# Will this change to a Trainium2 kernel pass its check?

The kernel runs 3 model parts in a row (internlm, longf, tinymoe) on the 8 cores of one Trainium2 chip. It is written with Tile and Bass and kept as a source tree under src/, which a build step joins into one file. The check builds it, runs it in the instruction-level simulator with the race detector on, and compares the outputs with a reference. The source before the change passes.

## The change

~~~diff
--- a/src/common/arena.py
+++ b/src/common/arena.py
@@ -9,16 +9,16 @@
 C = B + 38912
 LAST = C + 3 * PIECE
 assert LAST + 1152 <= 229344
-SLOTS = [A, B, A + PIECE, A + 2 * PIECE, R1 + 1664, R1 + 13952, C, B + PIECE, B + 2 * PIECE, R1 + 26240, C + PIECE, C + 2 * PIECE]
+SLOTS = [A, B, A + PIECE, A + 2 * PIECE, R1 + 1664, R1 + 13952, C, B + PIECE, B + 2 * PIECE, C + PIECE, C + 2 * PIECE, R1 + 26240]
 BANKS = {
     0: "x transposed (chunks 0..7); scores of units 6, 7 and 8; scores of longf units 12, 15; longf output, down and the sum of its parts; expert sum",
-    1: "x transposed (chunks 8..15); q/k transposed of tiles 3, 4; scores of unit 8; weights of unit 9; internlm output, the rest and tile 0; longf down; expert sum",
-    2: "q/k/v, even tiles; scores of unit 9; longf k of tile 0; weights of odd longf units; longf up; expert sum",
-    3: "q/k/v, odd tiles; scores of unit 9; longf q/v of tile 0; mix of odd longf units; longf up; gate, even",
-    4: "q/k transposed of tiles 0..2, weights of a unit transposed; x1 transposed; norms; up, even",
-    5: "scores, even units; internlm output for longf; longf k of tile 1; longf up; gate, odd; added slices",
-    6: "scores, odd units; internlm output for longf; longf q/v of tile 1; y0 turned back; longf down; up, odd",
-    7: "gates of the expert layer; mix of a unit; y0 of tile 0 turned back; longf down; rows of the expert layer (5 and 6 too); expert sum",
+    1: "x transposed (chunks 8..15); q/k transposed of tile 4; scores of unit 8; weights of unit 9; internlm output, the last tile for longf, tile 0 and the rest; longf down; expert sum",
+    2: "q/k/v, even tiles; scores of unit 9; longf k of the second tile; weights of odd longf units; longf up; y0 turned back; expert sum",
+    3: "q/k/v, odd tiles; internlm output for longf; scores of unit 9; longf q/v of the second tile; mix of odd longf units; longf up; y0 of tile 0 turned back; gate, even",
+    4: "q/k transposed of tiles 0..3, weights of a unit transposed; x1 transposed; norms; up, even",
+    5: "scores, even units; internlm output for longf; longf k of the first tile; longf up; gate, odd; added slices",
+    6: "scores, odd units; internlm output for longf; longf q/v of the first tile; longf down; up, odd",
+    7: "mix of a unit; gates of the expert layer; longf down; rows of the expert layer (5 and 6 too); expert sum",
 }
 class Places:
     def __init__(self, tensors):
--- a/src/internlm/deliver.py
+++ b/src/internlm/deliver.py
@@ -6,17 +6,18 @@
 def pe(k):
     pe, t, s = k.nc.tensor, k.t, k.s
     pe.wait_ge(s.yp, 2)
-    for n, (bank, rows, parts) in enumerate(((6, 128, [t.yT[:, j, b] for j in range(OWN) for b in range(BLOCKS)]), (7, FIRST, [t.yT0[:, b] for b in range(BLOCKS)]))):
+    pe.wait_ge(s.ge, 3)
+    for n, (bank, rows, parts) in enumerate(((2, 128, [t.yT[:, j, b] for j in range(OWN) for b in range(BLOCKS)]), (3, FIRST, [t.yT0[:, b] for b in range(BLOCKS)]))):
         for m, part in enumerate(parts):
             last = pe.transpose(k.bank16[bank][0:rows, 128 * m : 128 * m + 128], part, t.ident)
         last.then_inc(s.nt, 1)
 def act(k):
     a, t, s = k.nc.scalar, k.t, k.s
     a.wait_ge(s.nt, 1)
-    a.copy(t.yn.rearrange("t j n -> t (j n)"), k.bank16[6]).then_inc(s.nv, 1)
+    a.copy(t.yn.rearrange("t j n -> t (j n)"), k.bank16[2]).then_inc(s.nv, 1)
     a.wait_ge(s.x2s, X_OUT)
     a.wait_ge(s.nt, 2)
-    a.copy(t.yn0, k.bank16[7][0:FIRST, 0 : 128 * BLOCKS]).then_inc(s.nv, 1)
+    a.copy(t.yn0, k.bank16[3][0:FIRST, 0 : 128 * BLOCKS]).then_inc(s.nv, 1)
 def pool(k, ranks):
     g, t, s = k.nc.gpsimd, k.t, k.s
     for arm in g.switch_core_id(n=IDS):
--- a/src/longf/mlp.py
+++ b/src/longf/mlp.py
@@ -50,10 +50,11 @@
     if q == 0:
         if tile == 0:
             pe.wait_ge(s.xf, 1)
-            pe.wait_ge(s.ys, 2)
+            pe.wait_ge(s.ys, 3)
             k.stream.wait(pe, "bdown", "wd")
         else:
-            pe.wait_ge(s.nv, 2)
+            pe.wait_ge(s.me, FIRST_UNIT + UNITS)
+            pe.wait_ge(s.ex, FIRST_UNIT + UNITS)
         for lo, hi in parts:
             pe.matmul(y[:, lo:hi], t.quarter[32:33, :], t.rows[32:33, lo:hi], start=True, stop=False, skip_group_check=True)
     pe.wait_ge(s.ge, q + 1)
--- a/src/order/longf.py
+++ b/src/order/longf.py
@@ -25,44 +25,38 @@
 def pe(k):
     for u in (10, 11, 12):
         attend.scores_pe(k, u)
+    first.first_pe(k, 0, 1)
     attend.turn_pe(k, 10)
-    first.first_pe(k, 0, 1)
+    attend.scores_pe(k, 13)
     attend.turn_pe(k, 11)
     attend.mix_pe(k, 10)
+    attend.scores_pe(k, 14)
     first.first_pe(k, 1, 2)
     attend.turn_pe(k, 12)
     attend.mix_pe(k, 11)
-    first.first_pe(k, 2, 4)
+    attend.scores_pe(k, 15)
+    first.first_pe(k, 2, 3)
+    attend.turn_pe(k, 13)
     attend.mix_pe(k, 12)
-    for u in (13, 14, 15):
-        attend.scores_pe(k, u)
-    first.rest_begin_pe(k, False)
-    first.rest_pe(k, False, 2, 0, 4)
-    attend.turn_pe(k, 13)
-    first.rest_pe(k, False, 2, 4, 8)
+    first.first_pe(k, 3, 4)
     attend.turn_pe(k, 14)
     attend.mix_pe(k, 13)
-    first.rest_pe(k, False, 3, 0, 4)
     attend.turn_pe(k, 15)
     attend.mix_pe(k, 14)
-    first.rest_pe(k, False, 3, 4, 8)
     attend.mix_pe(k, 15)
 def act(k):
-    for step, u in zip("xxtxttxxtxtt", (10, 11, 10, 12, 11, 12, 13, 14, 13, 15, 14, 15)):
+    for step, u in zip("xxtxtxtxtxtt", (10, 11, 10, 12, 11, 13, 12, 14, 13, 15, 14, 15)):
         (attend.exp_act if step == "x" else attend.turned_act)(k, u)
 def dve(k):
     steps = {"m": attend.max_dve, "w": attend.weigh, "o": attend.mixed_dve}
-    for step, u in zip("mmwmwowoo", (10, 11, 10, 12, 11, 10, 12, 11, 12)):
+    for step, u in zip("mmwmwomwomwomwowoo", (10, 11, 10, 12, 11, 10, 13, 12, 11, 14, 13, 12, 15, 14, 13, 15, 14, 15)):
         steps[step](k, u)
     first.first_dve(k)
-    for step, u in zip("mmwmwowoo", (13, 14, 13, 15, 14, 13, 15, 14, 15)):
-        steps[step](k, u)
-    first.rest_dve(k, False)
     gates.diagonal_dve(k)
 def pool(k):
     for arm in k.nc.gpsimd.switch_core_id(n=IDS):
+        scatter.send(k, arm)
         gather.first_part(k, arm)
-        scatter.send(k, arm)
         gather.rest_part(k, arm)
 PROGRAMS = (sp, pool, pe, act, dve)
 
--- a/src/order/mlp.py
+++ b/src/order/mlp.py
@@ -14,18 +14,18 @@
     mplan.load_pieces(k, 6, 7)
     enter.sent_sp(k, (0, 1, 2))
 def pe(k):
+    output.begin_pe(k)
+    first.rest_begin_pe(k, False)
+    for b in (2, 3):
+        first.rest_pe(k, False, b, 0, 8)
+    gates.pe(k)
+    output.pe(k)
     first.rest_begin_pe(k, True)
-    first.rest_pe(k, True, 2, 0, 8)
-    gates.pe(k)
-    output.begin_pe(k)
-    first.rest_pe(k, True, 3, 0, 4)
-    output.pe(k)
-    first.rest_pe(k, True, 3, 4, 8)
     output.pair_pe(k)
-    warm.pe(k, 2, 5)
+    first.rest_pe(k, True, 2, 0, 4)
     mlp.turn_pe(k)
-    warm.pe(k, 4, 5)
-    deliver.pe(k)
+    first.rest_pe(k, True, 2, 4, 8)
+    first.rest_pe(k, True, 3, 0, 8)
     for q in range(3):
         mlp.up_pe(k, q)
     for tile in range(2):
@@ -40,12 +40,11 @@
         enter.pick_pe(k)
         enter.pair_pe(k)
         enter.spread_scale_pe(k)
-        warm.pe(k, 15, 5)
-    enter.idle_pe(k, 16, 5)
+    deliver.pe(k)
+    warm.pe(k, 8, 5)
 def act(k):
     output.act(k)
     k.nc.scalar.preload_act_table_set("gelu_apprx_tanh_and_others")
-    deliver.act(k)
     for q in range(3):
         mlp.gelu_act(k, q)
     k.nc.scalar.preload_act_table_set("natural_log_exp_and_others")
@@ -55,11 +54,13 @@
     for _ in enter.owners(k.nc.scalar):
         enter.squares_act(k)
         enter.rms_act(k)
+    deliver.act(k)
 def dve(k):
+    first.rest_dve(k, False)
     gates.dve(k)
     output.dve(k)
+    mlp.turned_dve(k)
     first.rest_dve(k, True)
-    mlp.turned_dve(k)
     output.rest_dve(k)
     for tile in range(2):
         parts.copy(k, tile, k.nc.vector)
@@ -70,11 +71,10 @@
         enter.scaled_dve(k)
 def pool(k):
     mlp.share_pool(k)
-    first.add_pool(k)
-    deliver.pool(k, range(4, 8))
     parts.pool(k, 0)
     parts.pool(k, 1)
+    first.add_pool(k)
     enter.pool(k)
-    deliver.pool(k, range(4))
+    deliver.pool(k, range(8))
 PROGRAMS = (sp, pool, pe, act, dve)
 
--- a/src/tinymoe/experts.py
+++ b/src/tinymoe/experts.py
@@ -7,7 +7,7 @@
     pe, t, s, j = k.nc.tensor, k.t, k.s, PIECES.index((kind, e))
     if j == 0:
         pe.wait_ge(s.hs, SOURCES)
-        pe.wait_ge(s.ge, 3)
+        pe.wait_ge(s.nv, 2)
     if e >= 2:
         pe.wait_ge(s.sl if kind == "gate" else s.hd, e - 1)
     w, acc = getattr(t, f"piece{j}"), rows(k, kind, e)
--- a/src/tinymoe/plan.py
+++ b/src/tinymoe/plan.py
@@ -24,7 +24,7 @@
     zone_a = [(s.tx, 2 * TILES), (s.sq, there(TILES - 1)), (s.acc, TILES)]
     units = [(s.pv, UNITS)]
     sends = [(s.nt, 2), (s.x1s, MIX_OUT), (s.x1ps, PART_OUT), (s.x2s, X_OUT)]
-    return [[(s.tx, 6), (s.sq, 9)], [], zone_a, zone_a, units, units, [(s.lo, 1)], [(s.oo, 3)], [(s.oo, 3)], sends, [(s.up, 3)], [(s.dn, 2), (s.yp, 2)]][j]
+    return [[(s.tx, 6), (s.sq, 9)], [], zone_a, zone_a, units, units, [(s.lo, 1)], [(s.oo, 3)], [(s.oo, 3)], [(s.up, 3)], [(s.dn, 2), (s.yp, 2)], sends][j]
 def small(k):
     parts = [(k.t.gt, k.ins["tinymoe_gates"][:]), (k.t.gm, k.ins["tinymoe_g_m"].rearrange("(p c) -> p c", c=CHUNKS))]
     return [(*k.stream.book(name, 1), *part) for name, part in zip(("gates", "gm"), parts)]
~~~

## Review

The change moves deliver, reorders the PE and DVE streams, swaps slots and alters waits. Which files make up src/, so that each side of the touched semaphores and banks can be found?

~~~text
$ wc -l src/*
    1 src/NAME
  206 src/build.py
   33 src/common/arena.py
   42 src/common/consts.py
   27 src/common/exchange.py
   28 src/common/layernorm.py
    5 src/common/matmul.py
    6 src/common/root.py
   22 src/common/routes.py
   63 src/common/softmax.py
   30 src/common/stream.py
    6 src/common/types.py
    9 src/common/warm.py
   44 src/internlm/attend.py
   25 src/internlm/config.py
   47 src/internlm/deliver.py
   27 src/internlm/gather.py
   23 src/internlm/heads.py
   29 src/internlm/norm.py
   72 src/internlm/output.py
   56 src/internlm/plan.py
   45 src/internlm/project.py
   23 src/internlm/turn.py
   38 src/longf/attend.py
   17 src/longf/config.py
   35 src/longf/finish.py
   27 src/longf/handover.py
   64 src/longf/mlp.py
   42 src/longf/output.py
   33 src/longf/parts.py
   44 src/longf/plan.py
   41 src/longf/project.py
   12 src/longf/scatter.py
   48 src/main.py
  271 src/order/attention.py
   36 src/order/experts.py
   67 src/order/longf.py
   79 src/order/mlp.py
   10 src/schedule.py
   12 src/tinymoe/config.py
   29 src/tinymoe/down.py
   76 src/tinymoe/enter.py
   38 src/tinymoe/experts.py
   21 src/tinymoe/gates.py
   49 src/tinymoe/plan.py
   51 src/tinymoe/reduce.py
 2009 total
~~~

The listing showed 46 entries; by the diff, order/mlp.py and order/longf.py hold the reordered engine streams. What do the unchanged lines of order/mlp.py put around the moved steps on each engine?

~~~text
$ cat -n src/order/mlp.py | sed -n '1,79p'
1	from src.common import warm
2	from src.internlm import deliver
3	from src.internlm import output as first
4	from src.longf import finish, mlp, output, parts, plan, scatter
5	from src.tinymoe import enter, gates
6	from src.tinymoe import plan as mplan
7	def sp(k):
8	    scatter.out_sp(k)
9	    plan.load_rows(k, "wd", 4, 6)
10	    mplan.load_pieces(k, 2, 3)
11	    mlp.out_sp(k)
12	    mplan.load_pieces(k, 3, 6)
13	    parts.out_sp(k)
14	    mplan.load_pieces(k, 6, 7)
15	    enter.sent_sp(k, (0, 1, 2))
16	def pe(k):
17	    first.rest_begin_pe(k, True)
18	    first.rest_pe(k, True, 2, 0, 8)
19	    gates.pe(k)
20	    output.begin_pe(k)
21	    first.rest_pe(k, True, 3, 0, 4)
22	    output.pe(k)
23	    first.rest_pe(k, True, 3, 4, 8)
24	    output.pair_pe(k)
25	    warm.pe(k, 2, 5)
26	    mlp.turn_pe(k)
27	    warm.pe(k, 4, 5)
28	    deliver.pe(k)
29	    for q in range(3):
30	        mlp.up_pe(k, q)
31	    for tile in range(2):
32	        for q in range(3):
33	            mlp.down_pe(k, tile, q)
34	    parts.begin_pe(k)
35	    warm.pe(k, 3, 5)
36	    parts.add_pe(k)
37	    finish.pe(k)
38	    for _ in enter.owners(k.nc.tensor):
39	        warm.pe(k, 4, 5)
40	        enter.pick_pe(k)
41	        enter.pair_pe(k)
42	        enter.spread_scale_pe(k)
43	        warm.pe(k, 15, 5)
44	    enter.idle_pe(k, 16, 5)
45	def act(k):
46	    output.act(k)
47	    k.nc.scalar.preload_act_table_set("gelu_apprx_tanh_and_others")
48	    deliver.act(k)
49	    for q in range(3):
50	        mlp.gelu_act(k, q)
51	    k.nc.scalar.preload_act_table_set("natural_log_exp_and_others")
52	    for tile in range(2):
53	        parts.copy(k, tile, k.nc.scalar)
54	    finish.act(k)
55	    for _ in enter.owners(k.nc.scalar):
56	        enter.squares_act(k)
57	        enter.rms_act(k)
58	def dve(k):
59	    gates.dve(k)
60	    output.dve(k)
61	    first.rest_dve(k, True)
62	    mlp.turned_dve(k)
63	    output.rest_dve(k)
64	    for tile in range(2):
65	        parts.copy(k, tile, k.nc.vector)
66	    finish.dve(k)
67	    for _ in enter.owners(k.nc.vector):
68	        enter.picked_dve(k)
69	        enter.scale_dve(k)
70	        enter.scaled_dve(k)
71	def pool(k):
72	    mlp.share_pool(k)
73	    first.add_pool(k)
74	    deliver.pool(k, range(4, 8))
75	    parts.pool(k, 0)
76	    parts.pool(k, 1)
77	    enter.pool(k)
78	    deliver.pool(k, range(4))
79	PROGRAMS = (sp, pool, pe, act, dve)
~~~

The deliver step was moved behind the enter steps. What else does internlm/deliver.py do on Pool and SP, and which banks and tiles does it read?

~~~text
$ cat -n src/internlm/deliver.py | sed -n '1,47p'
1	from src.common.exchange import send
2	from src.common.routes import CORES, EIGHT, IDS, rank, to_any
3	from src.internlm.config import BLOCKS, FIRST, MATES, MIX_OUT, OWN, PART_OUT, columns_of, tile_of
4	from src.longf.config import X_OUT
5	SENDS = 2 * (OWN + 1)
6	def pe(k):
7	    pe, t, s = k.nc.tensor, k.t, k.s
8	    pe.wait_ge(s.yp, 2)
9	    for n, (bank, rows, parts) in enumerate(((6, 128, [t.yT[:, j, b] for j in range(OWN) for b in range(BLOCKS)]), (7, FIRST, [t.yT0[:, b] for b in range(BLOCKS)]))):
10	        for m, part in enumerate(parts):
11	            last = pe.transpose(k.bank16[bank][0:rows, 128 * m : 128 * m + 128], part, t.ident)
12	        last.then_inc(s.nt, 1)
13	def act(k):
14	    a, t, s = k.nc.scalar, k.t, k.s
15	    a.wait_ge(s.nt, 1)
16	    a.copy(t.yn.rearrange("t j n -> t (j n)"), k.bank16[6]).then_inc(s.nv, 1)
17	    a.wait_ge(s.x2s, X_OUT)
18	    a.wait_ge(s.nt, 2)
19	    a.copy(t.yn0, k.bank16[7][0:FIRST, 0 : 128 * BLOCKS]).then_inc(s.nv, 1)
20	def pool(k, ranks):
21	    g, t, s = k.nc.gpsimd, k.t, k.s
22	    for arm in g.switch_core_id(n=IDS):
23	        me = rank(arm)
24	        if me not in ranks:
25	            continue
26	        die = me // MATES
27	        for lo, at, n in columns_of(me):
28	            for j in range(OWN):
29	                row = 128 * tile_of(die, j)
30	                g.wait_ge(s.nv, 1)
31	                send(g, to_any(arm, 0), t.y0[row : row + 128, lo : lo + n], t.yn[:, j, at : at + n], s.y0r, s.y0s)
32	            g.wait_ge(s.nv, 2)
33	            send(g, to_any(arm, 0), t.y0[FIRST * die : FIRST * die + FIRST, lo : lo + n], t.yn0[:, at : at + n], s.y0r, s.y0s)
34	def arrived_sp(k):
35	    sp, s = k.nc.sync, k.s
36	    sp.wait_ge(s.x1s, MIX_OUT)
37	    sp.wait_ge(s.x1ps, PART_OUT)
38	    sp.wait_ge(s.y0s, EIGHT * SENDS)
39	    for arm in sp.switch_core_id(n=IDS):
40	        if rank(arm) == 0:
41	            sp.wait_ge(s.y0r, EIGHT * CORES * SENDS)
42	    sp.clobber_nop([sp.lower_ap(k.t.y0)])
43	    sp.nop().then_inc(s.y0d, 1)
44	def rest_sp(k):
45	    for arm in k.nc.sync.switch_core_id(n=IDS):
46	        if rank(arm) == 0:
47	            k.nc.sync.wait_ge(k.s.pa, 2)
~~~

The wait of mlp.down_pe on tile 1 changes from nv 2 to me and ex, and deliver.pe now waits on ge 3. Which banks, tiles and counts do the lines of longf/mlp.py use around them?

~~~text
$ cat -n src/longf/mlp.py | sed -n '1,64p'
1	from src.common.exchange import send_all
2	from src.common.matmul import accumulate
3	from src.common.routes import IDS, order, rank
4	from src.common.types import ACT
5	from src.longf.config import CHUNKS, FIRST_UNIT, HALF, HIDDEN, MATES, UNITS, X1_IN
6	ROWS = (2, 3, 5)
7	def turn_pe(k):
8	    pe, s = k.nc.tensor, k.s
9	    pe.wait_ge(s.te, FIRST_UNIT + UNITS)
10	    pe.wait_ge(s.xb, 1)
11	    for c in range(3):
12	        last = pe.transpose(k.bank16[4][:, 128 * c : 128 * c + 128], k.t.x1b[:, 128 * c : 128 * c + 128], k.t.ident)
13	    last.then_inc(s.xt, 1)
14	def turned_dve(k):
15	    k.nc.vector.wait_ge(k.s.xt, 1)
16	    k.nc.vector.tensor_copy(k.t.x1T.rearrange("p c h t -> p (c h t)"), k.bank16[4][:, 0:HALF]).then_inc(k.s.xv, 1)
17	def share_pool(k):
18	    g, t, s = k.nc.gpsimd, k.t, k.s
19	    for arm in g.switch_core_id(n=IDS):
20	        g.wait_ge(s.xv, 1)
21	        me = rank(arm)
22	        own = (t.xg[:, me % MATES].rearrange("p c h t -> p (c h t)"), t.x1T.rearrange("p c h t -> p (c h t)"), 0)
23	        send_all(g, arm, {peer: [own] for peer in order(me)[::2]}, s.x4r, s.x4s)
24	def out_sp(k):
25	    k.nc.sync.wait_ge(k.s.xv, 1)
26	def up_pe(k, q):
27	    pe, t, s, acc = k.nc.tensor, k.t, k.s, k.bank[ROWS[q]]
28	    if q == 0:
29	        k.stream.wait(pe, "bup", "wu")
30	        pe.wait_ge(s.me, FIRST_UNIT + UNITS)
31	    for f in range(2):
32	        lo = 128 * (2 * q + f)
33	        ones = t.ones[0:1, :].unsqueeze(1).to_broadcast([1, 2, 128])
34	        pe.matmul(acc[:, 256 * f : 256 * f + 256], t.rows[0:1, lo : lo + 128], ones, start=f == 0, stop=False, skip_group_check=True)
35	    if q == 0:
36	        pe.wait_ge(s.x4r, X1_IN)
37	    for f in range(2):
38	        lo = 128 * (2 * q + f)
39	        pairs = ((t.wu[:, c, lo : lo + 128], t.xg[:, :, c % 3, c // 3]) for c in range(CHUNKS))
40	        last = accumulate(pe, acc[:, 256 * f : 256 * f + 256], pairs, new=False)
41	    last.then_inc(s.up, 1)
42	def gelu_act(k, q):
43	    k.nc.scalar.wait_ge(k.s.up, q + 1)
44	    k.nc.scalar.activation(k.t.hid[:, 2 * q : 2 * q + 2].rearrange("p f t -> p (f t)"), k.bank[ROWS[q]], ACT.Gelu_apprx_tanh).then_inc(k.s.ge, 1)
45	def output_of(k, tile):
46	    return k.every[:, 6 * tile : 6 * tile + 2].rearrange("p b n -> p (b n)")[:, 0:768]
47	def down_pe(k, tile, q):
48	    pe, t, s, y = k.nc.tensor, k.t, k.s, output_of(k, tile)
49	    parts = ((0, 512), (512, 768))
50	    if q == 0:
51	        if tile == 0:
52	            pe.wait_ge(s.xf, 1)
53	            pe.wait_ge(s.ys, 2)
54	            k.stream.wait(pe, "bdown", "wd")
55	        else:
56	            pe.wait_ge(s.nv, 2)
57	        for lo, hi in parts:
58	            pe.matmul(y[:, lo:hi], t.quarter[32:33, :], t.rows[32:33, lo:hi], start=True, stop=False, skip_group_check=True)
59	    pe.wait_ge(s.ge, q + 1)
60	    for f in (2 * q, 2 * q + 1):
61	        for lo, hi in parts:
62	            last = pe.matmul(y[:, lo:hi], t.hid[:, f, 128 * tile : 128 * tile + 128], t.wd[:, f, lo:hi], start=False, stop=f == HIDDEN - 1, skip_group_check=True)
63	    if q == 2:
64	        last.then_inc(s.dn, 1)
~~~

The lines showed down tile 0 behind xf, ys and wd, and up behind wu, me and x4r. The slots in common/arena.py and their frees in tinymoe/plan.py were changed by position. How does it map a piece number to a slot and to its free waits?

~~~text
$ cat -n src/tinymoe/plan.py | sed -n '1,49p'
1	from src.common.arena import LAST, R1, R2, R4, SLOTS
2	from src.common.stream import SHORT
3	from src.common.types import BF, F32
4	from src.internlm.config import MIX_OUT, PART_OUT, TILES, UNITS
5	from src.internlm.norm import there
6	from src.longf.config import X_OUT
7	from src.tinymoe.config import CHUNKS, PIECES
8	PLACES = {
9	    "h": (R1 + 41600, (128, 3, 12, 32), BF), "y2": (R2 + 28288, (96, 1536), BF), "part": (R2 + 3712, (128, 12, 96), BF),
10	    "sg": (R2 + 19072, (128, 2, 4, 96), F32), "hid3": (R2 + 12928, (128, 2, 4, 96), BF),
11	    "got": (R4, (128, 8, 96), BF), "goth": (R4 + 1536, (64, 8, 96), BF), "gm": (R4 + 6400, (128, 12), BF), "gt": (R4 + 6432, (96, 5), BF),
12	    "gtf": (R4 + 6464, (96, 5), F32), "gb": (R4 + 6496, (128, 5, 96), F32), "xn": (R4 + 8416, (128, 384), BF), "hown": (R4 + 9184, (64, 12, 32), BF), "hx": (R2 + 32128, (64, 3, 12, 32), BF),
13	    "tb": (R4 + 9952, (96, 192), BF), "onesf": (LAST, (64, 64), F32), "pickr": (LAST + 256, (64, 32), F32), "picked": (LAST + 384, (64, 12, 32), BF), "diag": (R2 + 19072, (96, 5, 96), BF),
14	    **{f"piece{j}": (SLOTS[j % len(SLOTS)], (128, 4, 1536) if kind == "down" else (128, 12, 512), BF) for j, (kind, _) in enumerate(PIECES)},
15	}
16	LOCAL = "gp gq rq xs hp hw hr hs mg mu sl sb hd dw yy pd pa sm su".split()
17	REMOTE = [*(f"x5r{r}" for r in range(3)), "x6r0", "x6r1", "x7r"]
18	SENT = ["x5s", "x6s", "x7s"]
19	EARLY = 9
20	def room(k, j):
21	    s = k.s
22	    if j >= len(SLOTS):
23	        return [(s.mg, 1), (s.mu, 1), (s.mg, 2)][j - len(SLOTS) : j - len(SLOTS) + 1]
24	    zone_a = [(s.tx, 2 * TILES), (s.sq, there(TILES - 1)), (s.acc, TILES)]
25	    units = [(s.pv, UNITS)]
26	    sends = [(s.nt, 2), (s.x1s, MIX_OUT), (s.x1ps, PART_OUT), (s.x2s, X_OUT)]
27	    return [[(s.tx, 6), (s.sq, 9)], [], zone_a, zone_a, units, units, [(s.lo, 1)], [(s.oo, 3)], [(s.oo, 3)], sends, [(s.up, 3)], [(s.dn, 2), (s.yp, 2)]][j]
28	def small(k):
29	    parts = [(k.t.gt, k.ins["tinymoe_gates"][:]), (k.t.gm, k.ins["tinymoe_g_m"].rearrange("(p c) -> p c", c=CHUNKS))]
30	    return [(*k.stream.book(name, 1), *part) for name, part in zip(("gates", "gm"), parts)]
31	def parts_of(k, j):
32	    kind, e = PIECES[j]
33	    dst, src = getattr(k.t, f"piece{j}"), k.ins["tinymoe_w_" + kind][e]
34	    if kind == "down":
35	        src, step = src.rearrange("(f p) n -> p f n", p=128), 1
36	    else:
37	        src, step = src.rearrange("(p c) n -> p c n", c=CHUNKS), 2 if j < EARLY else 4
38	    return [(dst[:, c : c + step], src[:, c : c + step]) for c in range(0, dst.shape[1], step)]
39	def load_parts(k, j, lo, hi):
40	    name, parts = f"piece{j}", parts_of(k, j)
41	    if lo == 0:
42	        for sem, value in room(k, j):
43	            k.nc.sync.wait_ge(sem, value)
44	        k.stream.book(name, len(parts))
45	    for n, part in list(zip(k.stream.numbers[name], parts))[lo:hi]:
46	        k.stream.start(n, *part, SHORT if j < EARLY else None)
47	def load_pieces(k, lo, hi):
48	    for j in range(lo, hi):
49	        load_parts(k, j, 0, CHUNKS)
~~~

The late reads of yT and yT0 need their addresses. Where does internlm/plan.py place them, and which tiles lie at R1 + 26240?

~~~text
$ cat -n src/internlm/plan.py | sed -n '1,56p'
1	from src.common.arena import A, B, C, PIECE, R1, R4
2	from src.common.routes import IDS, rank
3	from src.common.types import BF, F32
4	from src.internlm.config import CHUNKS, FIRST, HEAD_CHUNKS, MATES, OWN, TILES, columns_of, tile_of
5	W = B + PIECE
6	PLACES = {
7	    "gain": (R1, (128, 16), BF), "cs": (R1 + 32, (128, 2, 5, 64), BF), "ssq": (R1 + 1312, (128, 8), F32), "rms": (R1 + 1344, (128, 8), F32),
8	    "lnv": (R1 + 1376, (128, 8), F32), "stat": (R1 + 1408, (128, 16, 4), F32), "rot": (R1 + 1664, (128, 2, 4, 3, 64), F32),
9	    "qk": (R1 + 7808, (128, 2, 3, 128), BF), "qkT": (R1 + 9344, (128, 3, 640), BF), "v": (R1 + 13184, (128, 5, 128), BF), "hT": (R1 + 14464, (128, 2, 16, 128), BF),
10	    "p": (R1 + 22656, (128, 2, 640), BF), "pn": (R1 + 25216, (128, 2, 640), BF), "pT": (R1 + 27776, (128, 2, 640), BF),
11	    "mine": (R1 + 30336, (128, 5, 256), BF), "xo": (R1 + 32896, (128, 2, 512), BF), "xo0": (R1 + 34944, (64, 512), BF),
12	    "yT": (R1 + 36992, (128, 2, 4, 128), BF), "yT0": (R1 + 39040, (128, 4, 64), BF), "yn": (R1 + 39552, (128, 2, 512), BF), "yn0": (R1 + 38528, (64, 512), BF),
13	    "junk": (R4, (128, 2048), BF),
14	    "x": (A, (128, 5, 2048), BF), "wq": (A + 20480, (128, 16, 256), BF), "wk": (A + 28672, (128, 16, 128), BF), "wv": (A + 32768, (128, 16, 128), BF),
15	    "wo": (W, (128, 8, 512), BF), "mixT": (W + 8192, (128, 5, 4, 2, 128), BF),
16	    "pf": (B + 3 * PIECE, (128, 2, 4, 128), BF), "pr": (R4 + 4096, (128, 2, 4, 128), BF), "pf0": (R1 + 35968, (128, 4, 64), BF), "pr0": (R1 + 36480, (128, 4, 64), BF),
17	    "own": (C + 34560, (128, 2, 2, 128), F32), "own0": (R1 + 26240, (128, 4, 64), F32),
18	}
19	LOCAL = "idl con sq tx xe acc rp ra ve kt ke sc mx ex rc nm nw pt te pv me pp pc ob yb0 oo ys yp nt nv".split()
20	REMOTE = [*(f"x1t{n}" for n in range(5)), *(f"x1p{n}" for n in range(4)), "y0r"]
21	SENT = ["x1s", "x1ps", "y0s"]
22	def rows_of_x(k, i):
23	    return k.t.x[:, i], k.ins["internlm_x"][128 * i : 128 * i + 128, :]
24	def load(k):
25	    t, ins, load = k.t, k.ins, k.stream.load
26	    by_chunk = lambda n: ins["internlm_" + n].rearrange("(p c) n -> p c n", c=CHUNKS)
27	    half = lambda dst, n, h: (dst[:, 8 * h : 8 * h + 8], by_chunk(n)[:, 8 * h : 8 * h + 8])
28	    load("x0", rows_of_x(k, 0))
29	    load("gain", (t.gain, ins["internlm_g_a"].rearrange("(p c) -> p c", c=CHUNKS)))
30	    numbers = {w: k.stream.book(w, 2) for w in ("wk", "wv")}
31	    for h in range(2):
32	        for w in ("wk", "wv"):
33	            k.stream.start(numbers[w][h], *half(getattr(t, w), "w_" + w[1], h))
34	        if h == 0:
35	            load("x1", rows_of_x(k, 1))
36	    load("wq", half(t.wq, "w_q", 0), half(t.wq, "w_q", 1))
37	    load("x2", rows_of_x(k, 2))
38	    by_tile = lambda n: ins["internlm_" + n].rearrange("(i p) e -> p i e", p=128)
39	    load("turn", (t.cs[:, 0], by_tile("cos")), (t.cs[:, 1], by_tile("sin")))
40	def load_more(k):
41	    for i in range(3, TILES):
42	        k.stream.load(f"x{i}", rows_of_x(k, i))
43	def load_output(k):
44	    t, x = k.t, k.ins["internlm_x"]
45	    numbers = k.stream.book("xo", 4), k.stream.book("wo", 4)
46	    for arm in k.nc.sync.switch_core_id(n=IDS):
47	        die = rank(arm) // MATES
48	        rows = x[128 * tile_of(die, 0) : 128 * tile_of(die, OWN)].rearrange("(j p) n -> p j n", j=OWN)
49	        w = k.ins["internlm_w_o"].rearrange("(d c p) n -> d p c n", c=HEAD_CHUNKS, p=128)[die]
50	        own, own0, weights = [], [], []
51	        for lo, to, n in columns_of(rank(arm)):
52	            own.append((t.xo[:, :, to : to + n], rows[:, :, lo : lo + n]))
53	            own0.append((t.xo0[:, to : to + n], x[FIRST * die : FIRST * die + FIRST, lo : lo + n]))
54	            weights += [(t.wo[:, c : c + 4, to : to + n], w[:, c : c + 4, lo : lo + n]) for c in range(0, HEAD_CHUNKS, 4)]
55	        for j, part in zip((*numbers[0], *numbers[1]), (*own, *own0, *weights)):
56	            k.stream.start(j, *part)
~~~

The two plan.py listings gave room and places: pieces 9 to 11 keep matching waits. Deliver now runs after the enter steps on PE, ACT and Pool: which banks, tiles and semaphores does tinymoe/enter.py use?

~~~text
$ cat -n src/tinymoe/enter.py | sed -n '1,76p'
1	from src.common import root, warm
2	from src.common.consts import REP
3	from src.common.exchange import send_all
4	from src.common.routes import IDS, NEAR, order, rank
5	from src.common.types import ACT, ALU
6	from src.tinymoe.config import CHUNKS, HALF, ROWS, ROWS_IN, SOURCES
7	def owners(engine):
8	    for arm in engine.switch_core_id(n=IDS):
9	        if rank(arm) < SOURCES:
10	            yield arm
11	def idle_pe(k, count, bank):
12	    for arm in k.nc.tensor.switch_core_id(n=IDS):
13	        warm.pe(k, 0 if rank(arm) < SOURCES else count, bank)
14	def squares_act(k):
15	    k.nc.scalar.wait_ge(k.s.yb, 1)
16	    k.nc.scalar.activation(k.t.xn, k.t.y1b, ACT.Square, accum_out=k.t.ln[:, 4:5]).then_inc(k.s.rq, 1)
17	def pair_pe(k):
18	    k.nc.tensor.wait_ge(k.s.rq, 1)
19	    k.nc.tensor.wait_ge(k.s.yb, 1)
20	    k.nc.tensor.matmul(k.bank[4][:, 388:389], k.t.pair, k.t.ln[:, 4:5], start=True, stop=True).then_inc(k.s.rq, 1)
21	def rms_act(k):
22	    t, rq = k.t, k.s.rq
23	    k.nc.scalar.wait_ge(rq, 2)
24	    root.act(k, rq, 2, k.bank[4][:, 388:389], t.ln[:, 5:6], t.ln[:, 6:7], 1.0 / HALF, t.eps6)
25	def pick_pe(k):
26	    pe, t = k.nc.tensor, k.t
27	    pe.wait_ge(k.s.dd, 2)
28	    pe.wait_ge(k.s.yb, 1)
29	    columns = t.y1b.rearrange("r (q c) -> r c q", c=CHUNKS)
30	    for c in range(CHUNKS):
31	        for h in range(2):
32	            out = k.bank[7][32 * h : 32 * h + 32, ROWS * c : ROWS * c + ROWS]
33	            last = pe.matmul(out, columns[:, c], t.pick[:, ROWS * h : ROWS * h + ROWS], start=True, stop=True, skip_group_check=True)
34	    last.then_inc(k.s.hp, 1)
35	def scale_dve(k):
36	    k.nc.vector.wait_ge(k.s.rq, 4)
37	    k.nc.vector.tensor_scalar(k.t.pickr, k.t.pick[0:64, 0:ROWS], k.t.ln[0:64, 6:7], None, ALU.mult).then_inc(k.s.xs, 1)
38	def scales(k):
39	    return k.bank[4][0:64, 392 : 392 + ROWS]
40	def spread_scale_pe(k):
41	    k.nc.tensor.wait_ge(k.s.xs, 1)
42	    k.nc.tensor.matmul(scales(k), k.t.onesf, k.t.pickr, start=True, stop=True).then_inc(k.s.hp, 1)
43	    k.nc.tensor.wait_ge(k.s.hw, 2)
44	def picked_dve(k):
45	    k.nc.vector.wait_ge(k.s.hp, 1)
46	    k.nc.vector.tensor_copy(k.t.picked.rearrange("p c t -> p (c t)"), k.bank[7][0:64, 0 : ROWS * CHUNKS]).then_inc(k.s.hw, 1)
47	def scaled_dve(k):
48	    k.nc.vector.wait_ge(k.s.hw, 1)
49	    k.nc.vector.wait_ge(k.s.hp, 2)
50	    k.nc.vector.tensor_tensor(k.t.hown, k.t.picked, scales(k).unsqueeze(1).to_broadcast([64, CHUNKS, ROWS]), ALU.mult).then_inc(k.s.hw, 1)
51	def sent_sp(k, cores):
52	    for arm in k.nc.sync.switch_core_id(n=IDS):
53	        if rank(arm) in cores:
54	            k.nc.sync.wait_ge(k.s.hw, 2)
55	def pool(k):
56	    g, t, s = k.nc.gpsimd, k.t, k.s
57	    for arm in g.switch_core_id(n=IDS):
58	        if rank(arm) < SOURCES:
59	            g.wait_ge(s.hw, 2)
60	            send_all(g, arm, {peer: [(t.hx[:, rank(arm)], t.hown, 0)] for peer in order(rank(arm))}, getattr(s, f"x5r{rank(arm)}"), s.x5s, NEAR)
61	def spread_pe(k):
62	    pe, t, s = k.nc.tensor, k.t, k.s
63	    pe.wait_ge(s.con, REP)
64	    pe.wait_ge(s.ge, 3)
65	    pe.wait_ge(s.dc, 2)
66	    pe.wait_ge(s.dd, 2)
67	    for r in range(SOURCES):
68	        pe.wait_ge(getattr(s, f"x5r{r}"), ROWS_IN)
69	        pe.matmul(k.bank[5 + r][:, 0 : ROWS * CHUNKS], t.rep[0:64, :], t.hx[:, r], start=True, stop=True).then_inc(s.hr, 1)
70	def gain_dve(k):
71	    dve, t = k.nc.vector, k.t
72	    k.stream.wait(dve, "gm")
73	    for r in range(SOURCES):
74	        dve.wait_ge(k.s.hr, r + 1)
75	        rows = k.bank[5 + r][:, 0 : ROWS * CHUNKS].rearrange("p (c t) -> p c t", c=CHUNKS)
76	        dve.tensor_tensor(t.h[:, r], rows, t.gm.unsqueeze(2).to_broadcast([128, CHUNKS, ROWS]), ALU.mult).then_inc(k.s.hs, 1)
~~~

What does order/experts.py run after order/mlp.py on each engine, and where do the waits on late piece slots and on delivery stand?

~~~text
$ cat -n src/order/experts.py | sed -n '1,36p'
1	from src.common import warm
2	from src.internlm import deliver
3	from src.longf import finish
4	from src.tinymoe import down, enter, experts, plan, reduce
5	def sp(k):
6	    plan.load_pieces(k, 7, 15)
7	def pe(k):
8	    enter.spread_pe(k)
9	    warm.pe(k, 2, 2)
10	    for e in range(5):
11	        experts.pe(k, "gate", e)
12	        experts.pe(k, "up", e)
13	        if e:
14	            down.pe(k, e - 1)
15	    down.pe(k, 4)
16	    warm.pe(k, 7, 3)
17	    reduce.sum_pe(k)
18	def act(k):
19	    k.nc.scalar.preload_act_table_set("silu_and_others")
20	    for e in range(5):
21	        experts.silu_act(k, e)
22	    for n in (1, 3):
23	        reduce.copy(k, n, k.nc.scalar)
24	def dve(k):
25	    enter.gain_dve(k)
26	    for e in range(5):
27	        experts.hidden_dve(k, e)
28	    for n in (0, 2):
29	        reduce.copy(k, n, k.nc.vector)
30	    reduce.sum_dve(k)
31	def pool(k):
32	    finish.pool(k)
33	    reduce.scatter_pool(k)
34	    reduce.finish_pool(k)
35	PROGRAMS = (sp, pool, pe, act, dve)
36	ARRIVAL, LAST = (deliver.arrived_sp,), (deliver.rest_sp, finish.arrived_sp)
~~~

The first expert group now waits on nv 2 instead of ge 3: which banks does tinymoe/experts.py write and in what order?

~~~text
$ cat -n src/tinymoe/experts.py | sed -n '1,38p'
1	from src.common.types import ACT, ALU
2	from src.tinymoe.config import BLOCKS, CHUNKS, PIECES, SOURCES, TOKENS
3	BANK = {"gate": (3, 5), "up": (4, 6)}
4	def rows(k, kind, e):
5	    return k.bank[BANK[kind][e % 2]][:, 0 : BLOCKS * TOKENS]
6	def pe(k, kind, e):
7	    pe, t, s, j = k.nc.tensor, k.t, k.s, PIECES.index((kind, e))
8	    if j == 0:
9	        pe.wait_ge(s.hs, SOURCES)
10	        pe.wait_ge(s.ge, 3)
11	    if e >= 2:
12	        pe.wait_ge(s.sl if kind == "gate" else s.hd, e - 1)
13	    w, acc = getattr(t, f"piece{j}"), rows(k, kind, e)
14	    parts = len(k.stream.numbers[f"piece{j}"])
15	    for n in range(parts):
16	        k.stream.wait_part(pe, f"piece{j}", n)
17	        for f in range(BLOCKS):
18	            for c in range(CHUNKS // parts * n, CHUNKS // parts * (n + 1)):
19	                y = acc[:, TOKENS * f : TOKENS * f + TOKENS]
20	                last = pe.matmul(y, w[:, c, 128 * f : 128 * f + 128], t.h[:, :, c], start=f == c == 0, stop=c == CHUNKS - 1, skip_group_check=True)
21	    last.then_inc(s.mg if kind == "gate" else s.mu, 1)
22	def silu_act(k, e):
23	    a, s = k.nc.scalar, k.s
24	    if e >= 2:
25	        a.wait_ge(s.hd, e - 1)
26	    a.wait_ge(s.mg, e + 1)
27	    a.activation(k.t.sg[:, e % 2].rearrange("p f t -> p (f t)"), rows(k, "gate", e), ACT.Silu).then_inc(s.sl, 1)
28	def hidden_dve(k, e):
29	    dve, t, s = k.nc.vector, k.t, k.s
30	    dve.wait_ge(s.sl, e + 1)
31	    gate = t.gb[:, e].unsqueeze(1).to_broadcast([128, BLOCKS, TOKENS])
32	    dve.tensor_tensor(t.sg[:, e % 2], t.sg[:, e % 2], gate, ALU.mult).then_inc(s.sb, 1)
33	    if e >= 2:
34	        dve.wait_ge(s.dw, e - 1)
35	    dve.wait_ge(s.sb, e + 1)
36	    dve.wait_ge(s.mu, e + 1)
37	    up = rows(k, "up", e).rearrange("p (f t) -> p f t", f=BLOCKS)
38	    dve.tensor_tensor(t.hid3[:, e % 2], t.sg[:, e % 2], up, ALU.mult).then_inc(s.hd, 1)
~~~

deliver.pe now fills bank 2 after ge 3, and order/experts.py runs warm.pe(k, 2, 2) after enter.spread_pe, ahead of the new nv 2 wait. Does common/warm.py write the bank given third, and does it wait on anything?

~~~text
$ cat -n src/common/warm.py | sed -n '1,9p'
1	def ones_pe(k, count, bank):
2	    k.nc.tensor.wait_ge(k.s.con, 1)
3	    rows = k.t.ones.unsqueeze(1).to_broadcast([128, 4, 128])
4	    for _ in range(count):
5	        k.nc.tensor.matmul(k.bank[bank], k.t.ones, rows, start=True, stop=True)
6	def pe(k, count, bank):
7	    rows = k.t.ident.unsqueeze(1).to_broadcast([128, 4, 128])
8	    for _ in range(count):
9	        k.nc.tensor.matmul(k.bank[bank], k.t.ident, rows, start=True, stop=True)
~~~

The lines of common/warm.py show that pe writes the whole named bank with start=True and waits on nothing. Bank 2 is thus at risk against the ACT copy to yn. The waits on nv in src/ must be known in full, as an unseen one could order warm.pe in bank 2: which lines name nv as a semaphore?

~~~text
$ grep -rnE '\bnv\b' src
src/internlm/plan.py:19:LOCAL = "idl con sq tx xe acc rp ra ve kt ke sc mx ex rc nm nw pt te pv me pp pc ob yb0 oo ys yp nt nv".split()
src/internlm/deliver.py:16:    a.copy(t.yn.rearrange("t j n -> t (j n)"), k.bank16[6]).then_inc(s.nv, 1)
src/internlm/deliver.py:19:    a.copy(t.yn0, k.bank16[7][0:FIRST, 0 : 128 * BLOCKS]).then_inc(s.nv, 1)
src/internlm/deliver.py:30:                g.wait_ge(s.nv, 1)
src/internlm/deliver.py:32:            g.wait_ge(s.nv, 2)
src/longf/mlp.py:56:            pe.wait_ge(s.nv, 2)
~~~

The lines on nv show one wait on PE, longf/mlp.py line 56, which the change takes out; the new one in experts.pe comes after warm.pe in bank 2. x5r reaches spread_pe just before it: which lines of src/ increment or wait on x5r, hx or ROWS_IN, and could one of them follow the ACT copies of deliver?

~~~text
$ grep -rnE 'x5r|\bhx\b|ROWS_IN|x5s' src
src/tinymoe/reduce.py:43:            g.wait_ge(s.x5s, ROWS_OUT)
src/tinymoe/config.py:9:ROWS_IN, ROWS_OUT = 2, 8 * 2
src/tinymoe/plan.py:12:    "gtf": (R4 + 6464, (96, 5), F32), "gb": (R4 + 6496, (128, 5, 96), F32), "xn": (R4 + 8416, (128, 384), BF), "hown": (R4 + 9184, (64, 12, 32), BF), "hx": (R2 + 32128, (64, 3, 12, 32), BF),
src/tinymoe/plan.py:17:REMOTE = [*(f"x5r{r}" for r in range(3)), "x6r0", "x6r1", "x7r"]
src/tinymoe/plan.py:18:SENT = ["x5s", "x6s", "x7s"]
src/tinymoe/enter.py:6:from src.tinymoe.config import CHUNKS, HALF, ROWS, ROWS_IN, SOURCES
src/tinymoe/enter.py:60:            send_all(g, arm, {peer: [(t.hx[:, rank(arm)], t.hown, 0)] for peer in order(rank(arm))}, getattr(s, f"x5r{rank(arm)}"), s.x5s, NEAR)
src/tinymoe/enter.py:68:        pe.wait_ge(getattr(s, f"x5r{r}"), ROWS_IN)
src/tinymoe/enter.py:69:        pe.matmul(k.bank[5 + r][:, 0 : ROWS * CHUNKS], t.rep[0:64, :], t.hx[:, r], start=True, stop=True).then_inc(s.hr, 1)
~~~

The last grep showed x5r sent in enter.py line 60, ahead of deliver on Pool, and awaited at line 68; neither line follows nv. Does the check report PE in warm.py against the ACT copy in deliver.py?

## Verdict

1. The change moves deliver behind the enter steps and its transposes from banks 6 and 7 to 2 and 3. deliver.pe waits on ge 3, so the gelu reads of 2 and 3 are over.
2. Memory: slot and wait move together. C + PIECE waits on up 3; C + 2 * PIECE on dn 2 and yp 2; R1 + 26240 on nt 2. yn0 overlaps yT and yT0, but its copy follows nt 2.
3. Still guarded: bank 3 for gate 0, by nv 2 in experts.pe.
4. Firing: order/experts.py line 9 runs warm.pe(k, 2, 2) between spread_pe and that wait. warm.py line 9 writes all of bank 2 without a wait. ACT copies bank 2 to yn after nt 1. spread_pe waits on con, ge, dc, dd and x5r; x5r is sent before deliver.pool, and nv is not among its causes. Nothing orders PE's write after ACT's read, where the old code had y0 in banks 6 and 7. This weighs most: a data race on bank 2.

Forecast: data race.

## The check

~~~text
tile_stack_internlm_longf_tinymoe.py: 44 modules, 1844 lines
E   concourse.bass_interp.WorkerRaceCondition: Worker process crashed during simulation: 1 (exit code 1), 2 (exit code 1), 3 (exit code 1), 4 (exit code 1)
E   Worker 1 raised bass_rust.PsumBankConflict: PSUM bank conflict (core 0): PE WRITE(banks) and the earlier Activation READ(banks) both use PSUM bank 2, partitions 0-31, and nothing orders them: the earlier instruction is Activation instruction #82 and engine PE is only synchronized with Activation instructions through #81. Two engines may not access one 2048-byte PSUM bank within the same 32-partition quadrant at the same time, reads included and whether or not their bytes overlap (here partitions 0-127 on Activation and 0-127 on PE): the bank is one single-ported RAM per partition and the hardware does not arbitrate. On trn2 the NEFF runs to completion and NRT reports TRAINIUM_NC_ERROR_TYPE_PSUM_COLLISION (NRT_EXEC_COMPLETED_WITH_ERR, code 1004), a colliding read can return corrupted data and a colliding Activation or DVE write is mostly dropped; measured for every pairing of a PE write, an Activation read or write and a DVE read or write in one block, clean across quadrants and across banks. Order the two with a semaphore wait, or put them on different banks. (neuron-cc's schedul
E   Prior Instruction I-52653 : ACT TensorCopy wait:S[nt]>=1 out=[dt.bfloat16@timed_kernel/yn_126_set:[[1024, 128], [1, 1024]]] in=[dt.bfloat16@banks_set+2048:[[8192, 128], [1, 1024]]]  update:S[nv]++1 layer=timed_kernel
E   Current Instruction I-56125 :  PE Matmult out=[dt.float32@banks_set+1024:[[4096, 128], [1, 512]]] in=[dt.bfloat16@timed_kernel/ident_94_set:[[128, 128], [0, 4], [1, 128]], dt.bfloat16@timed_kernel/ident_94_set:[[128, 128], [1, 128]]] start_tensor_calc=True stop_tensor_calc=True tile_size=(128, 128) tile_position=(0, 0)  layer=timed_kernel
E   Prior READ AP: PhysicalAccessPattern(ap=[[8192, 128], [1, 1024]], offset=2048, dtype=dt.bfloat16, dynamic_ap_info=None, memref='banks', memsetref='banks_set', shape_register=None, bass_ap=None)
E   Current WRITE AP: PhysicalAccessPattern(ap=[[4096, 128], [1, 512]], offset=1024, dtype=dt.float32, dynamic_ap_info=None, memref='banks', memsetref='banks_set', shape_register=None, bass_ap=None)
E   Prior Instruction Traceback:
E     File "test_sim_stack_internlm_longf_tinymoe.py", line 1161, in test_tile_stack_internlm_longf_tinymoe
E       _rtest()
E     File "test_sim_stack_internlm_longf_tinymoe.py", line 867, in test_tile_stack_internlm_longf_tinymoe
E       _ret = tile_stack_internlm_longf_tinymoe_kernel(tc, ins, outs)
E     File "src/main.py:45, in tile_stack_internlm_longf_tinymoe_kernel
E       section(k, name, programs, begun and getattr(k.s, begun), {n: getattr(k.s, sem) for n, sem in outputs.items()})
E     File "src/main.py:25, in section
E       program(k)
E     File "src/order/mlp.py:57, in order_mlp__act
E       internlm_deliver__act(k)
E     File "src/internlm/deliver.py:17, in internlm_deliver__act
E       a.copy(t.yn.rearrange("t j n -> t (j n)"), k.bank16[2]).then_inc(s.nv, 1)
E   Current Instruction Traceback:
E     File "test_sim_stack_internlm_longf_tinymoe.py", line 1161, in test_tile_stack_internlm_longf_tinymoe
E       _rtest()
E     File "test_sim_stack_internlm_longf_tinymoe.py", line 867, in test_tile_stack_internlm_longf_tinymoe
E       _ret = tile_stack_internlm_longf_tinymoe_kernel(tc, ins, outs)
E     File "src/main.py:45, in tile_stack_internlm_longf_tinymoe_kernel
E       section(k, name, programs, begun and getattr(k.s, begun), {n: getattr(k.s, sem) for n, sem in outputs.items()})
E     File "src/main.py:25, in section
E       program(k)
E     File "src/order/experts.py:9, in order_experts__pe
E       common_warm__pe(k, 2, 2)
E     File "src/common/warm.py:9, in common_warm__pe
E       k.nc.tensor.matmul(k.bank[bank], k.t.ident, rows, start=True, stop=True)
E   (The other workers' errors are in this exception's `raised`, and on stderr.)
1 failed
~~~

## Finding the cause

The check names PE's warm matmul in bank 2 at order/experts.py line 9 against the ACT copy to yn, as traced. Four workers crashed, so a second cause is possible. Which messages of the other workers stand in check.log?

~~~text
$ grep -rnE 'PsumBankConflict|RaceCondition|Error:|SemaphoreRace|raised' check.log
238:E   concourse.bass_interp.WorkerRaceCondition: Worker process crashed during simulation: 1 (exit code 1), 2 (exit code 1), 3 (exit code 1), 4 (exit code 1)
239:E   Worker 1 raised bass_rust.PsumBankConflict: PSUM bank conflict (core 0): PE WRITE(banks) and the earlier Activation READ(banks) both use PSUM bank 2, partitions 0-31, and nothing orders them: the earlier instruction is Activation instruction #82 and engine PE is only synchronized with Activation instructions th
275:E   (The other workers' errors are in this exception's `raised`, and on stderr.)
~~~

The lines found give worker 1's message alone. Another bank may serve warm.pe in order/experts.py; by output_of in longf/mlp.py, down tile 0 writes banks 0 and 1. Which lines of src/ address bank 1, or the banks through every or bank16?

~~~text
$ grep -rnE 'bank(16)?\[|\bevery\b|_bank\(|summed\(' src
src/tinymoe/gates.py:17:    pe.matmul(k.bank[7][:, 0 : EXPERTS * TOKENS], t.ones[0:TOKENS, :], t.diag.rearrange("t e u -> t (e u)"), start=True, stop=True).then_inc(s.gq, 1)
src/tinymoe/gates.py:21:    dve.tensor_copy(t.gb.rearrange("p e t -> p (e t)"), k.bank[7][:, 0 : EXPERTS * TOKENS]).then_inc(s.gp, 1)
src/tinymoe/down.py:4:    return k.bank[BANK[g]][:, 0 : 3 * TOKENS]
src/tinymoe/experts.py:5:    return k.bank[BANK[kind][e % 2]][:, 0 : BLOCKS * TOKENS]
src/tinymoe/reduce.py:21:    pe, t, y = k.nc.tensor, k.t, k.bank[5][0:TOKENS, 0:SLICE]
src/tinymoe/reduce.py:31:    k.nc.vector.tensor_copy(k.t.tb, k.bank[5][0:TOKENS, 0:SLICE]).then_inc(k.s.su, 1)
src/tinymoe/reduce.py:32:    k.nc.vector.tensor_copy(k.t.y2[:, 0:SLICE], k.bank[5][0:TOKENS, 0:SLICE]).then_inc(k.s.su, 1)
src/tinymoe/enter.py:20:    k.nc.tensor.matmul(k.bank[4][:, 388:389], k.t.pair, k.t.ln[:, 4:5], start=True, stop=True).then_inc(k.s.rq, 1)
src/tinymoe/enter.py:24:    root.act(k, rq, 2, k.bank[4][:, 388:389], t.ln[:, 5:6], t.ln[:, 6:7], 1.0 / HALF, t.eps6)
src/tinymoe/enter.py:32:            out = k.bank[7][32 * h : 32 * h + 32, ROWS * c : ROWS * c + ROWS]
src/tinymoe/enter.py:39:    return k.bank[4][0:64, 392 : 392 + ROWS]
src/tinymoe/enter.py:46:    k.nc.vector.tensor_copy(k.t.picked.rearrange("p c t -> p (c t)"), k.bank[7][0:64, 0 : ROWS * CHUNKS]).then_inc(k.s.hw, 1)
src/tinymoe/enter.py:69:        pe.matmul(k.bank[5 + r][:, 0 : ROWS * CHUNKS], t.rep[0:64, :], t.hx[:, r], start=True, stop=True).then_inc(s.hr, 1)
src/tinymoe/enter.py:75:        rows = k.bank[5 + r][:, 0 : ROWS * CHUNKS].rearrange("p (c t) -> p c t", c=CHUNKS)
src/main.py:27:            done[begun, 1] = [k.every, *(k.t.tensors[n] for n in sorted(k.t.used - set(outputs)))]
src/main.py:34:    k.bank, k.bank16, k.every = arena.banks(nc)
src/internlm/turn.py:13:            last = pe.transpose(k.bank16[b][:, 128 * c : 128 * c + 128], chunks[:, 8 * b + c], t.ident)
src/internlm/turn.py:23:    dve.tensor_tensor(t.hT[:, i % 2, 8 * b : 8 * b + 8], k.bank16[b].rearrange("p (c t) -> p c t", c=8), gain, ALU.mult).then_inc(k.s.xe, 1)
src/internlm/output.py:13:        out = k.bank[bank][:, 128 * b : 128 * b + 128]
src/internlm/output.py:22:    k.nc.tensor.matmul(k.bank[bank][:, 0:256], k.t.ident, part, start=False, stop=True, skip_group_check=True).then_inc(k.s.ob, 1)
src/internlm/output.py:25:    k.nc.vector.tensor_copy(k.t.pf[:, j, 0:2].rearrange("p b t -> p (b t)"), k.bank[bank][:, 0:256]).then_inc(k.s.pc, 1)
src/internlm/output.py:28:    k.nc.vector.tensor_copy(k.t.yT[:, j, 0:2].rearrange("p b t -> p (b t)"), k.bank[bank][:, 0:256]).then_inc(k.s.yb0, 1)
src/internlm/output.py:30:    pe, t, s, y = k.nc.tensor, k.t, k.s, k.bank[1].rearrange("p (b t) -> p b t", b=BLOCKS)
src/internlm/output.py:41:    return k.bank[1][:, 256 * (b - 2) : 256 * (b - 1)]
src/internlm/output.py:57:    dve, t, y = k.nc.vector, k.t, k.bank[1].rearrange("p (b t) -> p b t", b=BLOCKS)
src/internlm/output.py:62:    dve, t, rest = k.nc.vector, k.t, k.bank[1].rearrange("p (b j t) -> p j b t", b=2, j=OWN)
src/internlm/project.py:7:    pe, t, acc = k.nc.tensor, k.t, k.bank[2 + i % 2]
src/internlm/project.py:29:    heads = k.bank[2 + i % 2][:, 0:384].rearrange("t (h e) -> t h e", h=3)
src/internlm/project.py:45:    a.activation(t.v[:, i], k.bank[2 + i % 2][:, 384:512], ACT.Copy, scale=t.rms[:, i : i + 1]).then_inc(k.s.ve, 1)
src/internlm/attend.py:6:        return i, g, 128, k.bank[0][:, 128 * g : 128 * g + 128], k.bank16[4]
src/internlm/attend.py:8:        return i, g, 128 * (i + 1), k.bank[5 + g], k.bank16[4]
src/internlm/attend.py:9:    two = k.every[:, 0:2] if g == 0 else k.every[:, 2:4]
src/internlm/attend.py:10:    return i, g, 640, two.rearrange("p b n -> p (b n)"), k.bank16[1 if g else 4]
src/internlm/attend.py:41:    softmax.mix_pe(k, u, k.bank[7][:, 0:128], [k.t.v[:, j] for j in range(i + 1)], free)
src/internlm/attend.py:44:    softmax.mixed(k, u, k.bank[7][:, 0:128], k.t.mine[:, i, 128 * g : 128 * g + 128], k.nc.vector)
src/internlm/deliver.py:12:            last = pe.transpose(k.bank16[bank][0:rows, 128 * m : 128 * m + 128], part, t.ident)
src/internlm/deliver.py:17:    a.copy(t.yn.rearrange("t j n -> t (j n)"), k.bank16[2]).then_inc(s.nv, 1)
src/internlm/deliver.py:20:    a.copy(t.yn0, k.bank16[3][0:FIRST, 0 : 128 * BLOCKS]).then_inc(s.nv, 1)
src/internlm/heads.py:5:    return k.bank16[4 if i < LAST else 1][:, 0:384].rearrange("e (h t) -> e h t", h=3)
src/common/warm.py:5:        k.nc.tensor.matmul(k.bank[bank], k.t.ones, rows, start=True, stop=True)
(73 lines in all)
~~~

The expert down step follows warm.pe on PE: which banks and waits do the lines of tinymoe/down.py use, so that a warm in bank 1 ahead of them is judged?

~~~text
$ cat -n src/tinymoe/down.py | sed -n '1,29p'
1	from src.tinymoe.config import BLOCKS, EXPERTS, GROUPS, PIECES, TOKENS
2	BANK = (0, 1, 2, 7)
3	def group(k, g):
4	    return k.bank[BANK[g]][:, 0 : 3 * TOKENS]
5	def block(k, b):
6	    return group(k, b // 3)[:, TOKENS * (b % 3) : TOKENS * (b % 3) + TOKENS]
7	def pe(k, e):
8	    pe, t, s, j = k.nc.tensor, k.t, k.s, PIECES.index(("down", e))
9	    if e == 0:
10	        pe.wait_ge(s.dc, 1)
11	        pe.wait_ge(s.dd, 2)
12	        for b in range(3 * len(GROUPS)):
13	            h, lo = b % 6 // 3, 128 * (b % 3)
14	            pe.matmul(block(k, b), t.y1b[:, lo : lo + 128], t.place[:, TOKENS * h : TOKENS * h + TOKENS], start=b % 3 == 0, stop=False, skip_group_check=True)
15	    pe.wait_ge(s.hd, e + 1)
16	    ends = e == EXPERTS - 1
17	    steps = [((f,), range(3 * len(GROUPS))) for f in range(BLOCKS // 2 if ends else BLOCKS)]
18	    steps += [((2, 3), range(3 * g, 3 * g + 3)) for g in (GROUPS if ends else ())]
19	    for fs, blocks in steps:
20	        for f in fs:
21	            k.stream.wait_part(pe, f"piece{j}", f)
22	        for b in blocks:
23	            for f in fs:
24	                w = getattr(t, f"piece{j}")[:, f, 128 * b : 128 * b + 128]
25	                last = pe.matmul(block(k, b), w, t.hid3[:, e % 2, f], start=False, stop=ends and f == BLOCKS - 1, skip_group_check=True)
26	        if ends and len(fs) == 2:
27	            last.then_inc(s.yy, 1)
28	    if not ends:
29	        last.then_inc(s.dw, 1)
~~~

Worker 1 (core 0) reports PE and Activation on bank 2; the messages of workers 2 to 4 are not printed, so a single cause is likely but not shown. The bank list was cut at 40 of 73 lines; down.py starts its own writes of banks 0, 1, 2 and 7 after gate 0. Does moving warm.pe to bank 1 pass the check?

The message names a PE matmul from warm.pe(k, 2, 2), order/experts.py line 9, against the earlier ACT copy of bank 2 to yn, deliver.py line 17. The change moved the y0 transposes to banks 2 and 3 and deliver behind the enter steps in order/mlp.py. deliver.act then increments nv, but PE meets wait_ge(s.nv, 2) only in experts.pe for gate 0, after the warm matmuls. spread_pe ahead of them waits on con, ge, dc, dd and x5r, none of which follows that copy. Bank 2 in lines 10 and 17 of the changed deliver.py, with the wait on nv now behind the warm, set it off. Bank 1 likely suits the warm: down tile 0 wrote it, spread_pe waits on dc 2 and dd 2 before the warm, and down.pe starts it afresh later on PE.

~~~diff
--- a/src/order/experts.py
+++ b/src/order/experts.py
@@ -6,7 +6,7 @@
     plan.load_pieces(k, 7, 15)
 def pe(k):
     enter.spread_pe(k)
-    warm.pe(k, 2, 2)
+    warm.pe(k, 2, 1)
     for e in range(5):
         experts.pe(k, "gate", e)
         experts.pe(k, "up", e)
~~~

The check likely passes. The warm matmuls then write bank 1 after spread_pe has waited on dc 2 and dd 2, while ACT copies bank 2 and bank 3; gate 0 still waits on nv 2 before PE writes bank 3, and down.pe comes later.

~~~text
tile_stack_internlm_longf_tinymoe.py: 44 modules, 1844 lines
Relative error of output 0 in the simulator: 3.482e-03
Relative error of output 1 in the simulator: 5.736e-03
Relative error of output 2 in the simulator: 6.972e-03
1 passed
~~~

## Why

The change makes deliver.pe transpose yT into bank 2 and puts deliver behind the enter steps in order/mlp.py. deliver.act copies bank 2 to yn and increments nv, but PE now meets its wait on nv 2 only in experts.pe for gate 0. Before that wait, warm.pe(k, 2, 2) in order/experts.py writes bank 2, and the waits of spread_pe do not cover the copy. Worker 1 (core 0) raised PsumBankConflict between this PE write and the ACT copy. With only the warm bank changed from 2 to 1 the check passed, which bears this out.

In these versions the warm write failed in the bank of an ACT copy that PE awaited only afterwards; it held before the change, with deliver's copies in banks 6 and 7 and awaited earlier, and at the end, in bank 1.

Read before the verdict: src/order/mlp.py:1-79, src/internlm/deliver.py:1-47, src/longf/mlp.py:1-64, src/tinymoe/plan.py:1-49, src/internlm/plan.py:1-56, src/tinymoe/enter.py:1-76, src/order/experts.py:1-36, src/tinymoe/experts.py:1-38, src/common/warm.py:1-9.
